# Will this change to a Trainium2 kernel pass its check?

The kernel runs 3 model parts in a row (siglip, confl, internlm) on the 8 cores of one Trainium2 chip. It is written with Tile and Bass and kept as a source tree under src/, which a build step joins into one file. The check builds it, runs it in the instruction-level simulator with the race detector on, and compares the outputs with a reference. The source before the change passes.

## The change

~~~diff
--- a/src/schedule.py
+++ b/src/schedule.py
@@ -17,43 +17,41 @@
     sg_attn.attention(e)
     sg_proj.residual_in(e)
     sg_ffn.prepare(e)
-    keep_warm(e, 6, 18)
+    keep_warm(e, 6, 4)
     e.stream.after(e.sg.mixr)
     cache.load_keys(e, range(0, 8))
     sg_proj.project(e)
     cf_load.vectors(e)
     il_load.vectors(e)
-    cf_load.rotary(e)
     e.stream.after(e.sg.hall1)
     cf_load.weights_qkv(e)
     cache.load_values(e, range(0, 2))
-    cache.load_keys(e, range(8, 10))
+    cache.load_keys(e, range(8, 11))
     cf_load.diagonals(e, range(0, 1))
-    keep_warm(e, 7, 1)
+    keep_warm(e, 7, 4)
     sg_ffn.up(e)
     cf_load.diagonals(e, range(1, 2))
     sg_ffn.down(e)
-    cf_ffn.prepare(e, "f1", e.cf.f1up, 6)
-    keep_warm(e, 6, 5)
+    cf_ffn.prepare(e, "f1", e.cf.f1up, 5)
+    cf_load.rotary(e)
     sg_ffn.total(e)
 def confl(e):
     cf_ffn.norm_first(e)
     cf_load.diagonals(e, range(2, 5))
-    cache.turn_keys(e, range(0, 5), by_act=True)
-    keep_warm(e, 5, 4)
+    cache.turn_keys(e, range(0, 4), by_act=True)
+    keep_warm(e, 5, 2)
     e.stream.after(e.cf.hall1)
     cf_load.weights_out(e)
     il_load.angles(e)
     cf_ffn.first(e)
     cf_qkv.prepare(e)
     cf_load.diagonals(e, range(5, 7))
-    cache.turn_keys(e, range(5, 8), by_act=True)
+    cache.turn_keys(e, range(4, 6), by_act=True)
     cf_ffn.total(e)
     cf_qkv.normed(e)
     cf_qkv.halo(e)
-    cache.turn_keys(e, range(8, 10), by_act=True)
+    cache.turn_keys(e, range(6, 11), by_act=True)
     cf_load.diagonals(e, range(7, 8))
-    keep_warm(e, 5, 4)
     e.stream.after(e.cf.hall1)
     cf_load.weights_pw1(e, 0)
     cf_load.weights_pw1(e, 1)
@@ -67,7 +65,7 @@
     sg_ffn.send(e)
     cf_proj.project(e)
     e.stream.after(e.cf.mixr)
-    cache.load_keys(e, range(10, 16))
+    cache.load_keys(e, range(11, 16))
     cf_load.weights_ffn2(e)
     sg_ffn.store(e)
     cf_qkv.release(e)
@@ -77,14 +75,14 @@
     conv.taps(e)
     conv.finish(e)
     cf_ffn.norm_second(e)
-    cache.turn_keys(e, range(10, 16))
+    cache.turn_keys(e, range(11, 16))
     il_qkv.merge(e, range(0, 5))
-    keep_warm(e, 5, 4)
+    keep_warm(e, 5, 2)
+    e.stream.after(e.cf.hall1)
+    cache.load_values(e, range(2, 3))
     last.ahead(e)
     il_qkv.merge(e, range(5, 8))
     last.ahead_down(e)
-    e.stream.after(e.cf.recvz)
-    cache.load_values(e, range(2, 3))
     last.others(e)
     last.norm_ahead(e)
     last.others_end(e)
~~~

## Review

The diff moves loads, regroups key turns and alters or drops warm-up calls inside src/schedule.py, and it gives only fragments of the order. Starting from the hunks themselves: what is the sequence of calls in lines 1-80 of src/schedule.py, and what stands around the moved cf_load.rotary, cache.load_keys and cache.turn_keys calls?

~~~text
$ cat -n src/schedule.py | sed -n '1,80p'
1	from src.common import consts
2	from src.common.order import keep_warm
3	from src.confl import attn as cf_attn, conv, ffn as cf_ffn, last, load as cf_load, out as cf_out, proj as cf_proj, qkv as cf_qkv
4	from src.internlm import attn as il_attn, cache, load as il_load, out as il_out, qkv as il_qkv
5	from src.siglip import attn as sg_attn, ffn as sg_ffn, load as sg_load, proj as sg_proj, qkv as sg_qkv
6	def siglip(e):
7	    sg_load.first(e)
8	    e.pid_dve = e.nc.vector.partition_id()
9	    keep_warm(e, 5, 12)
10	    sg_qkv.head(e)
11	    e.pid_pool = e.nc.gpsimd.partition_id()
12	    sg_load.weights(e)
13	    cf_load.weights_ffn1(e)
14	    cf_load.rows(e)
15	    il_load.rows(e)
16	    consts.edges(e)
17	    sg_attn.attention(e)
18	    sg_proj.residual_in(e)
19	    sg_ffn.prepare(e)
20	    keep_warm(e, 6, 18)
21	    e.stream.after(e.sg.mixr)
22	    cache.load_keys(e, range(0, 8))
23	    sg_proj.project(e)
24	    cf_load.vectors(e)
25	    il_load.vectors(e)
26	    cf_load.rotary(e)
27	    e.stream.after(e.sg.hall1)
28	    cf_load.weights_qkv(e)
29	    cache.load_values(e, range(0, 2))
30	    cache.load_keys(e, range(8, 10))
31	    cf_load.diagonals(e, range(0, 1))
32	    keep_warm(e, 7, 1)
33	    sg_ffn.up(e)
34	    cf_load.diagonals(e, range(1, 2))
35	    sg_ffn.down(e)
36	    cf_ffn.prepare(e, "f1", e.cf.f1up, 6)
37	    keep_warm(e, 6, 5)
38	    sg_ffn.total(e)
39	def confl(e):
40	    cf_ffn.norm_first(e)
41	    cf_load.diagonals(e, range(2, 5))
42	    cache.turn_keys(e, range(0, 5), by_act=True)
43	    keep_warm(e, 5, 4)
44	    e.stream.after(e.cf.hall1)
45	    cf_load.weights_out(e)
46	    il_load.angles(e)
47	    cf_ffn.first(e)
48	    cf_qkv.prepare(e)
49	    cf_load.diagonals(e, range(5, 7))
50	    cache.turn_keys(e, range(5, 8), by_act=True)
51	    cf_ffn.total(e)
52	    cf_qkv.normed(e)
53	    cf_qkv.halo(e)
54	    cache.turn_keys(e, range(8, 10), by_act=True)
55	    cf_load.diagonals(e, range(7, 8))
56	    keep_warm(e, 5, 4)
57	    e.stream.after(e.cf.hall1)
58	    cf_load.weights_pw1(e, 0)
59	    cf_load.weights_pw1(e, 1)
60	    cf_load.weights_pw2(e)
61	    cf_qkv.qkv(e)
62	    arrived = cf_attn.attention(e)
63	    cf_proj.window(e)
64	    sg_ffn.turned(e)
65	    keep_warm(e, 5, 6)
66	    arrived(hold=True)
67	    sg_ffn.send(e)
68	    cf_proj.project(e)
69	    e.stream.after(e.cf.mixr)
70	    cache.load_keys(e, range(10, 16))
71	    cf_load.weights_ffn2(e)
72	    sg_ffn.store(e)
73	    cf_qkv.release(e)
74	    conv.gate(e)
75	    il_load.weights_qkv(e)
76	    cf_ffn.prepare(e, "f2", e.cf.f2up, 0)
77	    conv.taps(e)
78	    conv.finish(e)
79	    cf_ffn.norm_second(e)
80	    cache.turn_keys(e, range(10, 16))
~~~

The hunks lie between lines 17 and 90 of src/schedule.py: cf_load.rotary moves from line 26 to after line 36, and the load of key 10 from line 70 to line 30. The import at line 4 names src/internlm/cache.py. What tiles do load_keys, turn_keys and load_values use, and on which engines?

~~~text
$ cat -n src/internlm/cache.py | sed -n '1,75p'
1	from src.common.order import aps, banks, sems
2	CHUNKS, RUN = 16, 8
3	def load_keys(e, chunks):
4	    past = e.ins["internlm_k_past"].rearrange("b o s e -> (b o s) e")
5	    for c in chunks:
6	        e.stream.whole((e.il.KT[c], past[c * 1024 : c * 1024 + 1024, :].rearrange("(p j) e -> p j e", j=RUN)))
7	def turn_keys(e, chunks, by_act=False):
8	    nc, A = e.nc, e.A
9	    pe, dv, ac = sems(e, "pe", "dv", "ac")
10	    for c in chunks:
11	        kt, bank = e.il.KT[c], 6 + c % 2
12	        on_act = by_act or c % 2
13	        who = ac if on_act else dv
14	        with e.tc.tile_critical(done={(pe, 1): aps(e.c.ident_b) + banks(e, bank), (who, 1): [kt[:], *banks(e, bank)]}):
15	            ps = A.bf(bank, 8, 128)
16	            for j in range(RUN):
17	                op = nc.tensor.transpose(ps[:, j, :], kt[:, j, :], e.c.ident_b[:])
18	            op.then_inc(pe, 1)
19	            dst = kt[:].rearrange("p b (j a) -> p j b a", j=RUN)
20	            src = ps.rearrange("p j (b a) -> p j b a", b=8)
21	            if on_act:
22	                nc.scalar.wait_ge(pe, 1)
23	                nc.scalar.copy(dst, src).then_inc(ac, 1)
24	            else:
25	                nc.vector.wait_ge(pe, 1)
26	                nc.vector.tensor_copy(dst, src).then_inc(dv, 1)
27	def load_values(e, chunks):
28	    past = e.ins["internlm_v_past"].rearrange("b o s e -> s (b o) e")
29	    e.stream.whole(*[(e.il.V[c], past[:, c * 32 : c * 32 + 32, :]) for c in chunks])
~~~

From the moved cf_load.rotary and the import at line 3 of src/schedule.py: what do rotary, diagonals and the vector loads in src/confl/load.py write, and into which tiles?

~~~text
$ cat -n src/confl/load.py | sed -n '1,75p'
1	from concourse import mybir
2	from src.common import consts
3	from src.common.order import aps, banks, sems
4	from src.common.stream import blocks
5	from src.confl.config import COL2, SCALE, TAPS, VEC, VEC2
6	OP = mybir.AluOpType
7	def rows(e):
8	    s, i = e.cf, e.ins
9	    e.stream.rows(s.rows, [(i["confl_" + n][:], 8, 128) for n in VEC])
10	    e.nc.gpsimd.memset(s.rows2[:], 0.0)
11	    e.stream.rows(s.rows2, [(i["confl_" + n][:], r, 128) for n, r in VEC2])
12	    e.stream.load(s.rows3, [(s.rows3[0:120, :], i["confl_taps"].rearrange("j (k p) -> (j k) p", p=128))])
13	    e.stream.load(s.cst, [(s.cst[:, n, :, :], i["confl_" + c].rearrange("(t p) f -> p t f", p=128)) for n, c in enumerate(("cos", "sin"))])
14	def vectors(e):
15	    nc, s = e.nc, e.cf
16	    consts.columns(e, 7, s.cols, s.rows, 128)
17	    consts.columns(e, 6, s.cols2, s.rows2, 34)
18	    consts.columns(e, 7, s.taps, s.rows3, 120)
19	    nc.vector.tensor_copy(s.b16[:], s.cols[:])
20	    b_q = s.cols2[:, COL2["b_q"] : COL2["b_q"] + 1]
21	    nc.vector.tensor_scalar(b_q, b_q, SCALE, None, op0=OP.mult)
22	def rotary(e):
23	    nc, s, A = e.nc, e.cf, e.A
24	    pe, dv, po = sems(e, "pe", "dv", "po")
25	    done = {(po, 2): aps(s.cst, s.rep), (pe, 2): aps(s.rep, e.c.ident_b) + banks(e, 6, 7), (dv, 2): aps(s.cos, s.sin) + banks(e, 6, 7)}
26	    with e.tc.tile_critical(done=done):
27	        for n, dst in enumerate((s.cos, s.sin)):
28	            for t in range(4):
29	                rep = s.rep[:, n, t, :].rearrange("p (q f) -> p q f", q=4)
30	                op = nc.gpsimd.tensor_copy(rep, s.cst[:, n, t, :].unsqueeze(1).to_broadcast([128, 4, 32]))
31	            op.then_inc(po, 1)
32	            nc.tensor.wait_ge(po, n + 1)
33	            for t in range(4):
34	                op = nc.tensor.transpose(A.bf(6 + n, 4, 128)[:, t, :], s.rep[:, n, t, :], e.c.ident_b[:])
35	            op.then_inc(pe, 1)
36	            nc.vector.wait_ge(pe, n + 1)
37	            nc.vector.tensor_copy(dst[:], A.bf(6 + n, 512)).then_inc(dv, 1)
38	def diagonals(e, blocks):
39	    nc, s, dv = e.nc, e.cf, e.sem["dv"]
40	    with e.tc.tile_critical(done={(dv, 1): aps(*[s.diag[k] for k in blocks], s.taps, e.c.ident_b)}):
41	        for k in blocks:
42	            for j in range(TAPS):
43	                op = nc.vector.tensor_scalar(s.diag[k][:, j, :], e.c.ident_b[:], s.taps[:, 8 * j + k : 8 * j + k + 1], None, op0=OP.mult)
44	        op.then_inc(dv, 1)
45	def weights_ffn1(e):
46	    s, i = e.cf, e.ins
47	    e.stream.whole((s.f1up, blocks(i["confl_w_f1up"])), (s.f1down, blocks(i["confl_w_f1down"])))
48	def weights_qkv(e):
49	    s, i = e.cf, e.ins
50	    e.stream.load(s.wqkv, [(s.wqkv[:, :, j * 128 : (j + 1) * 128], blocks(i["confl_w_" + n])) for j, n in enumerate("qkv")])
51	def weights_out(e):
52	    e.stream.whole((e.cf.wo, blocks(e.ins["confl_w_o"])))
53	def weights_pw1(e, half):
54	    w = (e.cf.pw1a, e.cf.pw1b)[half]
55	    e.stream.whole((w, blocks(e.ins["confl_w_pw1"])[:, 4 * half : 4 * half + 4, :]))
56	def weights_pw2(e):
57	    e.stream.whole((e.cf.pw2, blocks(e.ins["confl_w_pw2"])))
58	def weights_ffn2(e):
59	    s, i = e.cf, e.ins
60	    e.stream.whole((s.f2up, blocks(i["confl_w_f2up"])), (s.f2down, blocks(i["confl_w_f2down"])))
~~~

Lines 3-11 of cache.py showed that load_keys streams into e.il.KT[c], and turn_keys uses bank 6 + c % 2; lines 22-37 of load.py showed that rotary works through s.cst, s.rep, s.cos and s.sin on banks 6 and 7. The s there is e.cf. Where in src/confl/plan.py are these tiles placed, and who shares their bytes?

~~~text
$ cat -n src/confl/plan.py | sed -n '1,80p'
1	from src.common.arena import ACT, BF, CONST, F32, MID, W_A, W_B, W_C
2	from src.confl.config import K, W, WW
3	PLAN = {
4	    "rows": (MID + 8448, [128, 128], BF),
5	    "rows2": (CONST + 768, [128, 128], BF),
6	    "rows3": (MID + 8704, [128, 128], BF),
7	    "cst": (MID + 8960, [128, 2, 4, 32], BF),
8	    "rep": (MID + 9472, [128, 2, 4, 128], BF),
9	    "cols": (CONST + 2432, [128, 128], F32),
10	    "cols2": (CONST + 2944, [128, 36], F32),
11	    "b16": (CONST + 5664, [128, 128], BF),
12	    "taps": (CONST + 3104, [128, 120], F32),
13	    "cos": (CONST + 3584, [128, 512], BF),
14	    "sin": (CONST + 4608, [128, 512], BF),
15	    "f1up": (W_B, [128, K, 512], BF),
16	    "f1down": (W_B + 8192, [128, 4, 1024], BF),
17	    "wqkv": (W_C, [128, K, 384], BF),
18	    "wo": (W_C + 6144, [128, K, 1024], BF),
19	    "pw1a": (W_A + 16384, [128, 4, 2048], BF),
20	    "pw1b": (W_A + 32768, [128, 4, 2048], BF),
21	    "pw2": (W_B, [128, K, 1024], BF),
22	    "f2up": (W_C, [128, K, 512], BF),
23	    "f2down": (W_C + 8192, [128, 4, 1024], BF),
24	    **{f"diag{k}": (MID + 3840 * k, [128, 15, 128], BF) for k in range(8)},
25	    "xf": (ACT, [128, K, W], F32),
26	    "xb": (ACT + 2048, [128, K, W], F32),
27	    "cen": (ACT + 4096, [128, K, WW], F32),
28	    "sq": (ACT + 6592, [128, K, WW], BF),
29	    "h0": (ACT + 7840, [128, 4, W], BF),
30	    "h1": (ACT + 8352, [128, 4, W], BF),
31	    "hall0": (ACT + 9216, [128, 8, 4 * W], BF),
32	    "hall1": (ACT + 13312, [128, 8, 4 * W], BF),
33	    **{f"hid{m}": (ACT + 22528 + 1024 * m, [128, 512], BF) for m in range(4)},
34	    "rall": (ACT + 18432, [128, 8, W], F32),
35	    "xm": (ACT + 50432, [128, K, W], BF),
36	    "cb": (ACT + 51456, [128, K, W], BF),
37	    **{f"send{i}": (ACT + 27648 + 3072 * i, [128, 8, 192 if i < 2 else 128], BF) for i in range(3)},
38	    **{f"recv{i}": (ACT + 36864 + 3072 * i, [128, 8, 192 if i < 2 else 128], BF) for i in range(3)},
39	    "hs": (ACT + 20480, [128, K, 14], F32),
40	    "halo": (ACT + 22528, [128, 10, K, 14], F32),
41	    "qraw": (ACT + 27648, [128, 2, 512], BF),
42	    "k": (ACT + 29696, [128, 512], BF),
43	    "q0": (ACT + 30720, [128, 512], BF),
44	    "q1": (ACT + 48416, [128, 512], BF),
45	    "t1": (ACT + 31744, [128, 2, 512], BF),
46	    "t2": (ACT + 36864, [128, 2, 512], BF),
47	    "v": (ACT + 40960, [128, 4, 2, 65], BF),
48	    "P": (ACT + 9216, [128, 5, 512], BF),
49	    "small": (ACT + 20928, [128, 64], F32),
50	    "PT": (ACT + 31744, [128, 2, 4, 526], BF),
51	    "mixs": (ACT + 42016, [78, 8, 128], BF),
52	    "vT": (ACT + 44064, [128, 512], BF),
53	    "mixr": (ACT + 45088, [78, 8, 128], BF),
54	    "mixT": (ACT + 21184, [128, K, WW], BF),
55	    "xw": (ACT + 31744, [128, K, WW], F32),
56	    "xa": (ACT + 34240, [128, K, WW], F32),
57	    "sig": (ACT + 36736, [128, K, WW], F32),
58	    "u": (ACT + 39232, [128, K, WW], BF),
59	    "cv": (ACT + 27648, [128, K, W], F32),
60	    "hn0": (ACT + 29696, [128, 4, W], BF),
61	    "hn1": (ACT + 30208, [128, 4, W], BF),
62	    "us": (ACT + 40480, [128, K, W], BF),
63	    "xaw": (ACT + 22528, [128, K, WW], BF),
64	    "cbw": (ACT + 23776, [128, K, WW], BF),
65	    "hw0": (ACT + 25024, [128, 4, WW], BF),
66	    "hw1": (ACT + 25664, [128, 4, WW], BF),
67	    "recvx": (W_B, [128, 8, 64], F32),
68	    "recvz": (W_B + 2048, [128, 8, 128], BF),
69	    "xs": (MID + 2048, [128, 8, 64], F32),
70	    "sendz": (MID + 4096, [128, 8, 128], BF),
71	    **{f"hidz{m}": (MID + 6144 + 256 * m, [128, 128], BF) for m in range(4)},
72	    "xz": (MID + 7168, [128, K, 16], F32),
73	    "cenz": (MID + 7680, [128, K, 16], F32),
74	    "cgz": (MID + 29696, [128, K, 16], F32),
75	    "sqz": (MID + 30208, [128, K, 16], BF),
76	    "yz": (MID + 30464, [128, K, 16], BF),
77	    "xmz": (ACT + 46080, [128, K, 16], BF),
78	    "xbz": (ACT + 46336, [128, K, 16], F32),
79	    "yT": (ACT + 25600, [128, K, W], BF),
80	    "yn": (ACT + 48224, [128, 512], BF),
~~~

From e.il.KT and e.il.V in cache.py lines 6 and 29 and from cf.rep, cst, hall1 and recvz: at which offsets and in which files are the KT, V, hall1, recvz and f1up tiles set?

~~~text
$ grep -rnE '\bKT\b|\bV\b|hall1|recvz|\brep\b|\bcst\b|f1up|mixr' src
src/schedule.py:21:    e.stream.after(e.sg.mixr)
src/schedule.py:27:    e.stream.after(e.sg.hall1)
src/schedule.py:36:    cf_ffn.prepare(e, "f1", e.cf.f1up, 6)
src/schedule.py:44:    e.stream.after(e.cf.hall1)
src/schedule.py:57:    e.stream.after(e.cf.hall1)
src/schedule.py:69:    e.stream.after(e.cf.mixr)
src/schedule.py:86:    e.stream.after(e.cf.recvz)
src/internlm/attn.py:16:            op = nc.tensor.matmul(ps[:, :, b], lhsT=s.KT[b // 8][:, b % 8, :], rhs=s.qT[:, :, b], start=True, stop=True)
src/internlm/attn.py:22:        done[pe.at()] = aps(*s.KT, s.qT, s.st, c.ident_f) + banks(e, 1, 2)
src/internlm/attn.py:56:            op = nc.tensor.matmul(ps[:, :, b], lhsT=s.V[b // 32][:, b % 32, :], rhs=s.PT[:, :, b], start=False, stop=True, skip_group_check=True)
src/internlm/attn.py:70:        done[pe.at()] = aps(s.pb, s.vb, s.pdiag, s.PT, *s.V, c.ident_b) + banks(e, 0, 3)
src/internlm/plan.py:1:from src.common.arena import BF, CONST, F32, KT, MID, W_A, W_B, W_C
src/internlm/plan.py:10:    **{f"KT{c}": (KT + 2048 * c, [128, 8, 128], BF) for c in range(16)},
src/internlm/plan.py:11:    **{f"V{c}": (W_A + 8192 * c, [128, 32, 128], BF) for c in range(4)},
src/internlm/cache.py:6:        e.stream.whole((e.il.KT[c], past[c * 1024 : c * 1024 + 1024, :].rearrange("(p j) e -> p j e", j=RUN)))
src/internlm/cache.py:11:        kt, bank = e.il.KT[c], 6 + c % 2
src/internlm/cache.py:29:    e.stream.whole(*[(e.il.V[c], past[:, c * 32 : c * 32 + 32, :]) for c in chunks])
src/common/arena.py:10:KT = 96832
src/confl/proj.py:17:    used = {"src": [s.mixr, s.mixT], "x": [s.xw], "cols": [s.cols2], "out": [s.xa], "copy": [s.xaw]}
src/confl/proj.py:19:    proj.project(e, K, WW, s.wo, s.xw, s.xa, s.xaw, [0, 1, 2, 3], used, recv=s.mixr[:].rearrange("p r f -> p (r f)"), bias=bv, src=s.mixT)
src/confl/config.py:6:    "confl_w_f1up": (None, 8), "confl_b_f1up": (8,), "confl_w_f1down": (8, None),
src/confl/config.py:12:VEC2 = (("b_pw1", 16), ("b_v", 8), ("b_f1up", 4), ("b_f2up", 4), ("b_q", 1), ("b_k", 1))
src/confl/config.py:13:COL2 = {"b_pw1": 0, "b_v": 16, "b_f1up": 24, "b_f2up": 28, "b_q": 32, "b_k": 33, "b_vln": 34}
src/confl/last.py:37:        done[pe.at()] = aps(s.f2up, s.hall0, s.hall1) + banks(e, 0, 1, 2, 3, 4, 7)
src/confl/last.py:77:    e.X.scatter(s.recvz[:], s.sendz[:])
src/confl/last.py:126:        done[pe.at()] = aps(s.f2up, s.f2down, s.hall1, *s.hid) + banks(e, 0, 1, 2, 3, 5, 6, 7)
src/confl/last.py:141:            op = nc.tensor.matmul(A.f32(4, 128), lhsT=c.ident_b[:], rhs=s.recvz[:, r, :], start=r == 0, stop=r == 7)
src/confl/last.py:145:        done[pe.at()] = aps(s.recvz)
src/confl/attn.py:35:    return e.X.scattered(s.mixr[:], s.mixs[:])
src/confl/plan.py:7:    "cst": (MID + 8960, [128, 2, 4, 32], BF),
src/confl/plan.py:8:    "rep": (MID + 9472, [128, 2, 4, 128], BF),
src/confl/plan.py:15:    "f1up": (W_B, [128, K, 512], BF),
src/confl/plan.py:32:    "hall1": (ACT + 13312, [128, 8, 4 * W], BF),
src/confl/plan.py:53:    "mixr": (ACT + 45088, [78, 8, 128], BF),
src/confl/plan.py:68:    "recvz": (W_B + 2048, [128, 8, 128], BF),
src/confl/plan.py:84:ARRIVALS = ("mixr", "hall0", "hall1", "rall", "recv0", "recv1", "recv2", "recvx", "recvz", "halo", "zall", "yall")
src/confl/ffn.py:27:    s, b = e.cf, COL2["b_f1up"]
src/confl/ffn.py:28:    f.up(e, s.hall, s.rall, K, s.f1up, FF, s.cols2[:, b : b + 4], AF.Silu, s.hid, [s.cols2])
src/confl/load.py:13:    e.stream.load(s.cst, [(s.cst[:, n, :, :], i["confl_" + c].rearrange("(t p) f -> p t f", p=128)) for n, c in enumerate(("cos", "sin"))])
src/confl/load.py:25:    done = {(po, 2): aps(s.cst, s.rep), (pe, 2): aps(s.rep, e.c.ident_b) + banks(e, 6, 7), (dv, 2): aps(s.cos, s.sin) + banks(e, 6, 7)}
(58 lines in all)
~~~

src/confl/plan.py put cst at MID + 8960 and rep at MID + 9472, above diag0 and diag1 and inside diag2 at MID + 7680; V2 in src/internlm/plan.py line 11 shares W_A + 16384 with pw1a. Hazards: a siglip tile on cst or rep, a tile on KT10 now loaded early, pw1a read late. Which tiles of all plans lie in MID, KT and W_A, and where are pw1a, pw1b used?

~~~text
$ grep -rnE 'MID|\bKT\b|W_A|W_B|W_C|pw1a|pw1b|^ACT|^CONST' src
src/internlm/attn.py:16:            op = nc.tensor.matmul(ps[:, :, b], lhsT=s.KT[b // 8][:, b % 8, :], rhs=s.qT[:, :, b], start=True, stop=True)
src/internlm/attn.py:22:        done[pe.at()] = aps(*s.KT, s.qT, s.st, c.ident_f) + banks(e, 1, 2)
src/internlm/plan.py:1:from src.common.arena import BF, CONST, F32, KT, MID, W_A, W_B, W_C
src/internlm/plan.py:2:OLD = W_A + 32768
src/internlm/plan.py:4:    "rows": (MID + 11520, [128, 128], BF),
src/internlm/plan.py:9:    "wo": (W_C + 16384, [128, 16, 256], BF),
src/internlm/plan.py:10:    **{f"KT{c}": (KT + 2048 * c, [128, 8, 128], BF) for c in range(16)},
src/internlm/plan.py:11:    **{f"V{c}": (W_A + 8192 * c, [128, 32, 128], BF) for c in range(4)},
src/internlm/plan.py:12:    "z": (MID + 2048, [128, 8, 128], BF),
src/internlm/plan.py:13:    "sq": (MID + 4096, [128, 8, 128], BF),
src/internlm/plan.py:14:    "rowsz": (MID + 6144, [128, 1024], BF),
src/internlm/plan.py:29:    "yall": (W_B + 4096, [128, 8, 256], BF),
src/internlm/plan.py:30:    **{f"w{k}": (W_B + 8192 + 1024 * k, [128, 512], BF) for k in range(8)},
src/internlm/plan.py:31:    "tmp": (MID + 25600, [128, 2, 512], F32),
src/internlm/cache.py:6:        e.stream.whole((e.il.KT[c], past[c * 1024 : c * 1024 + 1024, :].rearrange("(p j) e -> p j e", j=RUN)))
src/internlm/cache.py:11:        kt, bank = e.il.KT[c], 6 + c % 2
src/common/arena.py:6:CONST = 0
src/common/arena.py:7:W_A = 6144
src/common/arena.py:8:W_B = 55872
src/common/arena.py:9:W_C = 72256
src/common/arena.py:10:KT = 96832
src/common/arena.py:11:MID = 129600
src/common/arena.py:12:ACT = 160320
src/confl/plan.py:1:from src.common.arena import ACT, BF, CONST, F32, MID, W_A, W_B, W_C
src/confl/plan.py:4:    "rows": (MID + 8448, [128, 128], BF),
src/confl/plan.py:6:    "rows3": (MID + 8704, [128, 128], BF),
src/confl/plan.py:7:    "cst": (MID + 8960, [128, 2, 4, 32], BF),
src/confl/plan.py:8:    "rep": (MID + 9472, [128, 2, 4, 128], BF),
src/confl/plan.py:15:    "f1up": (W_B, [128, K, 512], BF),
src/confl/plan.py:16:    "f1down": (W_B + 8192, [128, 4, 1024], BF),
src/confl/plan.py:17:    "wqkv": (W_C, [128, K, 384], BF),
src/confl/plan.py:18:    "wo": (W_C + 6144, [128, K, 1024], BF),
src/confl/plan.py:19:    "pw1a": (W_A + 16384, [128, 4, 2048], BF),
src/confl/plan.py:20:    "pw1b": (W_A + 32768, [128, 4, 2048], BF),
src/confl/plan.py:21:    "pw2": (W_B, [128, K, 1024], BF),
src/confl/plan.py:22:    "f2up": (W_C, [128, K, 512], BF),
src/confl/plan.py:23:    "f2down": (W_C + 8192, [128, 4, 1024], BF),
src/confl/plan.py:24:    **{f"diag{k}": (MID + 3840 * k, [128, 15, 128], BF) for k in range(8)},
src/confl/plan.py:67:    "recvx": (W_B, [128, 8, 64], F32),
src/confl/plan.py:68:    "recvz": (W_B + 2048, [128, 8, 128], BF),
(63 lines in all)
~~~

From e.stream.after in src/schedule.py, e.stream.whole in cache.py and load.py, and the import at line 4 of load.py: how does src/common/stream.py issue, order and gate the loads, and what does after wait for?

~~~text
$ cat -n src/common/stream.py | sed -n '1,70p'
1	RINGS = {"sync": 16, "scalar": 2, "gpsimd": 2}
2	class Stream:
3	    def __init__(self, tc):
4	        self.tc, self.turn = tc, dict.fromkeys(RINGS, 0)
5	        self.ring = {q: [tc.alloc_semaphore(f"load_{q}{i}") for i in range(n)] for q, n in RINGS.items()}
6	    def load(self, tile, parts, queue="sync"):
7	        sem = self.ring[queue][self.turn[queue] % RINGS[queue]]
8	        self.turn[queue] += 1
9	        with self.tc.tile_critical(done={(sem, 16 * len(parts)): [tile[:]]}):
10	            for out, src in parts:
11	                getattr(self.tc.nc, queue).dma_start(out=out, in_=src).then_inc(sem, 16)
12	    def whole(self, *items, queue="sync"):
13	        for tile, src in items:
14	            self.load(tile, [(tile[:], src)], queue)
15	    def rows(self, rows, parts):
16	        at, items = 0, []
17	        for vec, n, w in parts:
18	            items.append((rows[at : at + n, 0:w], vec.rearrange("(a b) -> a b", b=w)))
19	            at += n
20	        self.load(rows, items)
21	    def after(self, tile):
22	        sync = self.tc.nc.sync
23	        sync.keepalive_nop([sync.lower_ap(tile[:])])
24	def blocks(ap):
25	    return ap.rearrange("(k p) f -> p k f", p=128)
~~~

From keep_warm at line 2 of src/schedule.py and sems, aps, banks in load.py line 3: which bank does keep_warm write, with which count, and how are the done counts and semaphore names declared in src/common/order.py?

~~~text
$ cat -n src/common/order.py | sed -n '1,75p'
1	from concourse import mybir
2	AF = mybir.ActivationFunctionType
3	SEMS = {
4	    "pe": "PE", "ss": "PE scores", "tt": "PE turned", "pv": "PE mixes", "fp": "PE fill",
5	    "dv": "DVE", "mx": "DVE maxima", "ev": "DVE evacuations", "mo": "DVE mixes",
6	    "ac": "ACT", "pp": "ACT exponentials", "ea": "ACT evacuations", "fe": "ACT fill",
7	    "po": "Pool",
8	}
9	def allocate(tc):
10	    return {n: tc.alloc_semaphore(n) for n in SEMS}
11	def sems(e, *names):
12	    return [e.sem[n] for n in names]
13	class Count:
14	    def __init__(self, sem):
15	        self.sem, self.n = sem, 0
16	    def __call__(self, op):
17	        op.then_inc(self.sem, 1)
18	        self.n += 1
19	        return self.n
20	    def at(self, n=None):
21	        return (self.sem, self.n if n is None else n)
22	    def behind(self, engine):
23	        engine.wait_ge(self.sem, self.n)
24	        return self(engine.nop())
25	def counts(e, *names):
26	    return [Count(e.sem[n]) for n in names]
27	def table(e, func):
28	    return e.nc.scalar.activation(e.c.scrap[:, 1:2], e.c.scrap[:, 0:1], func)
29	def busy(e, bank, n):
30	    ones = e.c.ones_b
31	    for _ in range(n):
32	        op = e.nc.tensor.matmul(e.A.f32(bank, 512), lhsT=ones[:], rhs=ones[:, 0:1].to_broadcast([128, 512]), start=True, stop=True)
33	    return op
34	def keep_warm(e, bank, n, ahead=()):
35	    pe = e.sem["pe"]
36	    with e.tc.tile_critical(done={(pe, 1): [e.c.ones_b[:], *aps(*ahead), *banks(e, bank)]}):
37	        for w in ahead:
38	            op = e.nc.tensor.matmul(e.A.f32(bank, 512), lhsT=e.c.ones_b[:], rhs=w[:], start=True, stop=True)
39	        if n:
40	            op = busy(e, bank, n)
41	        op.then_inc(pe, 1)
42	def aps(*tensors):
43	    return [t[:] for t in tensors]
44	def banks(e, *numbers):
45	    return [e.A.bank[b][:] for b in numbers]
~~~

No answer yet on siglip, since the list broke off at 39 of 63 lines; stream.py line 23 showed after as a Sync nop reading a tile, and order.py line 36 showed keep_warm closing with pe at 1. V2 now loads before last.ahead. From src/confl/last.py in the grep: do last.ahead and ahead_down read pw1a, pw1b or W_A bytes, and which semaphores do they hold?

~~~text
$ cat -n src/confl/last.py | sed -n '1,80p'
1	from concourse import mybir
2	from src.common import ffn as f
3	from src.common.norm import over, spread
4	from src.common.order import aps, banks, counts, table
5	from src.confl.config import COL2, D, K, W
6	from src.confl.ffn import vec
7	OP, AF = mybir.AluOpType, mybir.ActivationFunctionType
8	OTHERS = 6
9	N = OTHERS * 64
10	N16 = 16
11	SUMS = (4, 5, 6)
12	def up(e, m, half, out, blocks):
13	    s = e.cf
14	    for k in range(4):
15	        w, rhs = s.f2up[:, 4 * half + k, m * 128 : (m + 1) * 128], s.hall[half][:, blocks, k * 64 : (k + 1) * 64]
16	        first = half + k == 0 and (blocks.start == 0 or m % 2 == 0)
17	        op = e.nc.tensor.matmul(out, lhsT=w, rhs=rhs, start=first, stop=4 * half + k == K - 1, skip_group_check=True)
18	    return op
19	def bias(e, m):
20	    b = COL2["b_f2up"] + m
21	    return e.cf.cols2[:, b : b + 1]
22	def ahead(e):
23	    nc, s, A = e.nc, e.cf, e.A
24	    pe, dv, ac = counts(e, "pe", "dv", "ac")
25	    hidden, z, o = [A.f32(b, 2, 2, 64)[:, i] for b in (4, 7) for i in range(2)], slice(OTHERS, 8), slice(0, OTHERS)
26	    rs = s.rall[:].rearrange("p r t -> p (r t)")[:, N:512]
27	    done = {}
28	    with e.tc.tile_critical(done=done):
29	        for m in range(4):
30	            up(e, m, 0, hidden[m], z)
31	        for m in range(2):
32	            up(e, m, 0, A.f32(m, OTHERS, 64), o)
33	        made = [pe(up(e, m, 1, hidden[m], z)) for m in range(4)]
34	        for m in range(2, 4):
35	            op = up(e, m, 0, A.f32(m, OTHERS, 64), o)
36	        pe(op)
37	        done[pe.at()] = aps(s.f2up, s.hall0, s.hall1) + banks(e, 0, 1, 2, 3, 4, 7)
38	        for i, bank in enumerate((4, 7)):
39	            part = A.f32(bank, 2, 128)
40	            nc.vector.wait_ge(pe.sem, made[2 * i + 1])
41	            nc.scalar.wait_ge(dv.sem, dv(nc.vector.tensor_tensor(part, part, rs.unsqueeze(1).to_broadcast([128, 2, 128]), OP.mult)))
42	            for m in (2 * i, 2 * i + 1):
43	                ac(nc.scalar.activation(s.hidz[m][:], part[:, m % 2, :], AF.Silu, bias=bias(e, m)))
44	                done[ac.at()] = aps(s.hidz[m])
45	        done[dv.at()] = aps(s.rall) + banks(e, 4, 7)
46	        done[ac.at()] += aps(s.cols2) + banks(e, 4, 7)
47	def ahead_down(e):
48	    nc, s, A = e.nc, e.cf, e.A
49	    pe, dv, ac = counts(e, "pe", "dv", "ac")
50	    done = {}
51	    with e.tc.tile_critical(done=done):
52	        for k in range(4):
53	            for m in range(8):
54	                op = nc.tensor.matmul(
55	                    A.f32(5 + m // 4, 4, 128)[:, m % 4, :], lhsT=s.f2down[:, k, m * 128 : (m + 1) * 128], rhs=s.hidz[k][:],
56	                    start=k == 0 and m % 4 == 0, stop=k == 3, skip_group_check=True,
57	                )
58	                if k == 3 and m % 4 == 3:
59	                    pe(op)
60	        done[pe.at()] = aps(s.f2down, *s.hidz) + banks(e, 5, 6)
61	        out = s.sendz[:].rearrange("p c (m a j) -> p m a c j", m=8, a=2)
62	        for i in range(2):
63	            src = A.f32(5 + i, 4, 2, 8, 8)
64	            if i:
65	                nc.scalar.wait_ge(pe.sem, pe.n)
66	                for m in range(4):
67	                    op = nc.scalar.copy(out[:, 4 + m], src[:, m])
68	                ac(op)
69	            else:
70	                nc.vector.wait_ge(pe.sem, pe.n - 1)
71	                for m in range(4):
72	                    op = nc.vector.tensor_copy(out[:, m], src[:, m])
73	                dv(op)
74	        done[dv.at()] = aps(s.sendz) + banks(e, 5)
75	        done[ac.at()] = aps(s.sendz) + banks(e, 6)
76	    nc.gpsimd.tensor_copy(s.xbz[:].rearrange("p m (a j) -> p a m j", a=2), s.recvx[:, OTHERS:8, :].rearrange("p a (m j) -> p a m j", m=K))
77	    e.X.scatter(s.recvz[:], s.sendz[:])
78	class Piece:
79	    def __init__(self, e, i, pe):
80	        self.e, self.i, self.pe, self.full = e, i, pe, []
~~~

From the MID and KT names in src/common/arena.py and the truncated plan list: which siglip tiles lie in MID, KT, W_A, W_B and W_C, so that cst or rep, kept longer, or KT10, loaded earlier, could meet one?

~~~text
$ grep -rnE 'MID|\bKT\b|W_A|W_B|W_C|pw1|\bBF\]?\)|F32\)|import' src/siglip/plan.py
1:from src.common.arena import ACT, BF, CONST, F32, KT, MID, W_A, W_B
2:from src.siglip.config import K, W
4:    "rows": (KT + 27648, [128, 128], BF),
5:    "cols": (CONST + 1824, [128, 72], F32),
6:    "b16": (CONST + 5920, [128, 9], BF),
7:    "wqkv": (W_A, [128, 3, K, 144], BF),
8:    "wo": (W_A + 7776, [128, K, 1152], BF),
9:    "wup": (W_A + 28512, [128, K, 538], BF),
10:    "wdown": (W_A + 38208, [128, 5, 1152], BF),
11:    **{f"xin{t}": (KT + 2304 * t, [128, 1152], BF) for t in range(4)},
12:    "xn": (KT + 9216, [128, 4, 1152], BF),
13:    "hT": (KT + 18432, [128, K, 512], BF),
14:    **{n: (ACT + 27648 + 1024 * i, [128, 512], BF) for i, n in enumerate(("q0", "q1", "k0", "k1"))},
15:    "v": (ACT + 31744, [128, 4, 2, 73], BF),
16:    "P": (KT + 9216, [128, 5, 512], BF),
17:    "PT": (ACT + 36000, [128, 2, 4, 512], BF),
18:    "small": (ACT + 51584, [128, 64], F32),
19:    "top": (ACT + 51840, [128, 16], F32),
20:    "mixs": (ACT + 44512, [64, 8, 144], BF),
21:    "mixr": (ACT + 46816, [64, 8, 144], BF),
22:    "xo": (ACT + 49120, [64, 1152], BF),
23:    "mixT": (ACT, [128, K, W], BF),
24:    "ga16": (ACT + 51424, [128, 2, K], BF),
25:    "ga": (ACT + 51488, [128, 2, K], F32),
26:    "x1": (ACT + 1152, [128, K, W], F32),
27:    "xb": (ACT + 3456, [128, K, W], F32),
28:    "rall": (ACT + 5760, [128, 8, W], F32),
29:    "sq": (ACT + 8064, [128, K, W], BF),
30:    "hall0": (ACT + 9216, [128, 8, 4 * W], BF),
31:    "hall1": (ACT + 13312, [128, 8, 5 * W], BF),
32:    "h0": (ACT + 18432, [128, 4, W], BF),
33:    "h1": (ACT + 18944, [128, 5, W], BF),
34:    **{f"hid{m}": (ACT + 19584 + 1024 * m, [128, 512], BF) for m in range(5)},
35:    "xm": (ACT + 24704, [128, K, W], BF),
36:    **{f"send{i}": (ACT + 27648 + 3072 * i, [128, 8, 192], BF) for i in range(3)},
37:    **{f"recv{i}": (ACT + 36864 + 3072 * i, [128, 8, 192], BF) for i in range(3)},
38:    "yT": (ACT + 47264, [128, K, W], BF),
39:    "yn": (ACT + 49280, [128, 576], BF),
40:    "yall": (ACT + 9216, [128, 8, 576], BF),
~~~

From pw1a and V2 sharing W_A + 16384, and cos and sin in load.py line 37: where are the pw1 tiles, s.cos, s.sin, s.cst and s.rep used over the tree?

~~~text
$ grep -rnE 'pw1|s\.cos|s\.sin|s\.cst|s\.rep\b|def (prepare|total|down|up|norm|gather)|hold=' src
src/schedule.py:58:    cf_load.weights_pw1(e, 0)
src/schedule.py:59:    cf_load.weights_pw1(e, 1)
src/schedule.py:66:    arrived(hold=True)
src/internlm/load.py:9:    e.stream.whole(*[(t, e.ins["internlm_" + n][:, :].to_broadcast([128, 64])) for n, t in (("cos", s.cos), ("sin", s.sin))])
src/internlm/qkv.py:60:        for t, tab in ((s.t1, s.cos), (s.t2, s.sin)):
src/internlm/qkv.py:72:        done[dv.at()] = aps(s.qT, s.t2, s.cos, s.sin) + banks(e, 0, 3)
src/common/ffn.py:6:def up(e, halls, rs, K, w, width, bias, func, hid, used):
src/common/ffn.py:30:def down(e, hid, width, w, send, recv):
src/common/ffn.py:60:def total(e, recv, scale, xb, outs, used):
src/common/exchange.py:10:    def gather(self, every, mine, hold=False):
src/common/exchange.py:15:        return lambda hold=False: self.cc.wait_inc(sem, inc, acquire=[every], block_collective=hold)
src/common/exchange.py:23:        return lambda hold=False: self.cc.wait_inc(sem, inc, acquire=[recv], block_collective=hold)
src/confl/config.py:12:VEC2 = (("b_pw1", 16), ("b_v", 8), ("b_f1up", 4), ("b_f2up", 4), ("b_q", 1), ("b_k", 1))
src/confl/config.py:13:COL2 = {"b_pw1": 0, "b_v": 16, "b_f1up": 24, "b_f2up": 28, "b_q": 32, "b_k": 33, "b_vln": 34}
src/confl/last.py:12:def up(e, m, half, out, blocks):
src/confl/last.py:132:def norm_ahead(e):
src/confl/last.py:173:    e.X.gather(s.zall[:], s.yz[:].rearrange("p m t -> p (m t)"), hold=True)
src/confl/last.py:195:    def total(self):
src/confl/plan.py:19:    "pw1a": (W_A + 16384, [128, 4, 2048], BF),
src/confl/plan.py:20:    "pw1b": (W_A + 32768, [128, 4, 2048], BF),
src/confl/conv.py:16:        (pe, 4): aps(s.pw1a, s.pw1b, s.hw0, s.hw1, s.rows2, e.c.ident_b) + banks(e, 0, 1, 2, 3), (ac, 2): aps(s.sig) + banks(e, 0, 2),
src/confl/conv.py:27:                            lhsT = (s.pw1a, s.pw1b)[half][:, k, m * 128 : (m + 1) * 128]
src/confl/ffn.py:8:def prepare(e, n, up, bank):
src/confl/ffn.py:13:def normed(e, n, x, xm, src):
src/confl/ffn.py:20:def total(e):
src/confl/ffn.py:23:def norm_first(e):
src/confl/ffn.py:30:def norm_second(e):
src/confl/ffn.py:36:    arrived(hold=True)
src/confl/load.py:13:    e.stream.load(s.cst, [(s.cst[:, n, :, :], i["confl_" + c].rearrange("(t p) f -> p t f", p=128)) for n, c in enumerate(("cos", "sin"))])
src/confl/load.py:25:    done = {(po, 2): aps(s.cst, s.rep), (pe, 2): aps(s.rep, e.c.ident_b) + banks(e, 6, 7), (dv, 2): aps(s.cos, s.sin) + banks(e, 6, 7)}
src/confl/load.py:27:        for n, dst in enumerate((s.cos, s.sin)):
src/confl/load.py:29:                rep = s.rep[:, n, t, :].rearrange("p (q f) -> p q f", q=4)
src/confl/load.py:30:                op = nc.gpsimd.tensor_copy(rep, s.cst[:, n, t, :].unsqueeze(1).to_broadcast([128, 4, 32]))
src/confl/load.py:34:                op = nc.tensor.transpose(A.bf(6 + n, 4, 128)[:, t, :], s.rep[:, n, t, :], e.c.ident_b[:])
src/confl/load.py:53:def weights_pw1(e, half):
src/confl/load.py:54:    w = (e.cf.pw1a, e.cf.pw1b)[half]
src/confl/load.py:55:    e.stream.whole((w, blocks(e.ins["confl_w_pw1"])[:, 4 * half : 4 * half + 4, :]))
src/confl/qkv.py:14:def prepare(e):
src/confl/qkv.py:19:def normed(e):
src/confl/qkv.py:31:        (dv, 5): aps(s.k), (dv, 8): aps(s.q0), (dv, 9): aps(s.q1), (dv, 10): aps(s.rall, s.qraw, s.t1, s.t2, s.cos, s.sin) + banks(e, 3, 4, 5, 6, 7),
(48 lines in all)
~~~

src/siglip/plan.py showed tiles in ACT, CONST, KT and W_A, none in MID; its hT on KT + 18432 meets KT10. In the printed list, conv.py line 27 reads pw1a, and last.ahead reads f2up. Open: rotary on banks 6 and 7, and prepare on bank 5, between sg_ffn.down and total. From f.up at ffn.py line 28: which banks do down and total in src/common/ffn.py declare, and do any stay live between?

~~~text
$ cat -n src/common/ffn.py | sed -n '1,80p'
1	from concourse import mybir
2	from src.common.order import aps, banks, sems, table
3	OP, AF = mybir.AluOpType, mybir.ActivationFunctionType
4	def tiles(n):
5	    return [(a, min(128, n - a)) for a in range(0, n, 128)]
6	def up(e, halls, rs, K, w, width, bias, func, hid, used):
7	    nc, A = e.nc, e.A
8	    pe, dv, ac = sems(e, "pe", "dv", "ac")
9	    ms, cut = tiles(width), K // 2
10	    done = {
11	        (pe, len(ms)): aps(w, *halls) + banks(e, *range(len(ms))), (dv, len(ms)): aps(rs) + banks(e, *range(len(ms))),
12	        (ac, len(ms)): aps(*used) + banks(e, *range(len(ms))),
13	    }
14	    for m, t in enumerate(hid):
15	        done[(ac, m + 1)] = [*done.get((ac, m + 1), []), t[:]]
16	    with e.tc.tile_critical(done=done):
17	        for i, (a, b) in enumerate(((0, cut), (cut, K))):
18	            for m, (f, n) in enumerate(ms):
19	                ps = A.f32(m, 8, 64)[0:n]
20	                for k in range(a, b):
21	                    rhs = halls[i][:, :, (k - a) * 64 : (k - a + 1) * 64]
22	                    op = nc.tensor.matmul(ps, lhsT=w[:, k, f : f + n], rhs=rhs, start=k == 0, stop=k == K - 1)
23	                if i:
24	                    op.then_inc(pe, 1)
25	                    nc.vector.wait_ge(pe, m + 1)
26	                    nc.vector.tensor_tensor(ps, ps, rs[0:n], OP.mult).then_inc(dv, 1)
27	                    nc.scalar.wait_ge(dv, m + 1)
28	                    nc.scalar.activation(hid[m][0:n, :], A.f32(m, 512)[0:n], func, bias=bias[0:n, m : m + 1]).then_inc(ac, 1)
29	    e.X.grant("hall", *halls, rs)
30	def down(e, hid, width, w, send, recv):
31	    nc, A = e.nc, e.A
32	    pe, dv, ac = sems(e, "pe", "dv", "ac")
33	    ks, m = tiles(width), 0
34	    for i, piece in enumerate(send):
35	        n = piece.shape[2] // 64
36	        bank = [(0 if i % 2 else 5) + j for j in range(n)]
37	        done = {
38	            (pe, n): aps(w, *hid) + banks(e, *bank),
39	            (dv, (n + 1) // 2): aps(piece), (ac, n // 2): aps(piece),
40	            (dv, (n + 1) // 2 + 1): banks(e, *bank[0::2]), (ac, n // 2 + 1): banks(e, *bank[1::2]),
41	        }
42	        with e.tc.tile_critical(done=done):
43	            for j in range(n):
44	                for k, (_, rows) in enumerate(ks):
45	                    op = nc.tensor.matmul(A.f32(bank[j], 512), lhsT=w[0:rows, k, m * 128 : (m + 1) * 128], rhs=hid[k][0:rows, :], start=k == 0, stop=k == len(ks) - 1)
46	                op.then_inc(pe, 1)
47	                dst, src = piece[:, :, j * 64 : (j + 1) * 64], A.f32(bank[j], 8, 64)
48	                if j % 2:
49	                    nc.scalar.wait_ge(pe, j + 1)
50	                    nc.scalar.copy(dst, src).then_inc(ac, 1)
51	                else:
52	                    nc.vector.wait_ge(pe, j + 1)
53	                    nc.vector.tensor_copy(dst, src).then_inc(dv, 1)
54	                m += 1
55	            for engine, sem, last in ((nc.vector, dv, (n + 1) // 2), (nc.scalar, ac, n // 2)):
56	                engine.wait_ge(sem, last)
57	                engine.nop().then_inc(sem, 1)
58	        e.X.claim(f"recv{i}")
59	        e.X.scatter(recv[i][:], piece[:])
60	def total(e, recv, scale, xb, outs, used):
61	    nc, c, A = e.nc, e.c, e.A
62	    pe, dv, ac = sems(e, "pe", "dv", "ac")
63	    bank, n = [3, 4, 0][: len(recv)], len(recv)
64	    done = {(pe, n): aps(c.ident_b, *recv) + banks(e, *bank), (dv, len(outs) * n): aps(*outs[1:], *used) + banks(e, *bank), (ac, 1): aps(c.scrap)}
65	    done.setdefault((dv, len(outs) * (n - 1) + 1), []).extend(aps(outs[0]))
66	    with e.tc.tile_critical(done=done):
67	        table(e, AF.Sqrt).then_inc(ac, 1)
68	        m = 0
69	        for i, piece in enumerate(recv):
70	            size = piece.shape[2] // 64
71	            for r in range(8):
72	                op = nc.tensor.matmul(A.f32(bank[i], size * 64), lhsT=c.ident_b[:], rhs=piece[:, r, :], start=r == 0, stop=r == 7)
73	            op.then_inc(pe, 1)
74	            nc.vector.wait_ge(pe, i + 1)
75	            for o in outs:
76	                nc.vector.scalar_tensor_tensor(o[:, m : m + size, :], A.f32(bank[i], size, 64), scale, xb[:, m : m + size, :], op0=OP.mult, op1=OP.add).then_inc(dv, 1)
77	            m += size
78	def sums(e, recv, bank):
79	    for b, piece in zip(bank, recv):
80	        for r in range(8):
~~~

Lines 36 and 40 of src/common/ffn.py declare the banks of each down piece with its copies, and line 63 gives total banks 3, 4 and 0; down leaves no value for total in banks 5, 6 or 7. Still unread: the body of prepare, the exchange, the norm before hall1 and the Tile rules on load semaphore reuse.

## Verdict

1. The change moves rotary to between sg_ffn.down and total, loads KT10 earlier, regroups key turns, loads V2 before last.ahead, and alters warm-up.
2. rep (plan.py line 8) spans MID + 9472 to MID + 11520; cst ends at 9472. diag0 and diag1 end at MID + 7680; diag2 overlaps both, but is still built after rotary (schedule.py line 41). siglip/plan.py places nothing in MID. This point is closed.
3. cos and sin are declared in confl/qkv.py line 31, in a block issued after the new place. This point is closed.
4. Rotary declares banks 6 and 7 (load.py line 25). Down copies out of its banks inside its criticals (ffn.py lines 36-57); total uses 3, 4 and 0 (line 63). This point is closed. prepare moves to bank 5; its body was unread, so it is only likely harmless.
5. KT10 at KT + 20480 overlaps siglip hT, as KT9 does at KT + 18432; likely its last reader ended in the siglip attention phase. Ranges 0-4, 4-6, 6-11 and 11-16 turn each key once, after its load.
6. V2 overlaps pw1a, the heaviest risk. conv.py line 27 reads it in the gate phase, before the new load; last.ahead and ahead_down read f2up and f2down. Overwrite order likely comes from the tile declarations in conv.py line 16.
7. The Sync nop on hall1, reuse of the 16 load semaphores, and the exchange stay open, weighed as unlikely to block, since producers precede consumers in program order.

Forecast: passes.

## The check

~~~text
tile_stack_siglip_confl_internlm.py: 37 modules, 1965 lines
Relative error of output 0 in the simulator: 3.684e-03
Relative error of output 1 in the simulator: 5.353e-03
Relative error of output 2 in the simulator: 6.357e-03
1 passed
~~~

## What the pass rests on

The changed kernel passed, with relative errors of 3.684e-03, 5.353e-03 and 6.357e-03, but the pass does not say which order carries it. The moved rotary must precede the block that overwrites its source: cst at MID + 8960 lies inside diag2, which spans MID + 7680 to MID + 11520. What happens when rotary is issued after that block?

Program order guards cst: rotary (load.py line 30) must read it before diagonals(range(2, 5)) builds diag2 over the same bytes. The patch moves just the rotary call behind that build. Pool should then read cst at bytes last written by the DVE through diag2, since Tile likely orders overlapping accesses in program order and has no reason to reject this sequence. The failure should be a bad read reported on cst at the Pool copy, before any output comparison.

~~~diff
--- a/src/schedule.py
+++ b/src/schedule.py
@@ -33,11 +33,11 @@
     cf_load.diagonals(e, range(1, 2))
     sg_ffn.down(e)
     cf_ffn.prepare(e, "f1", e.cf.f1up, 5)
-    cf_load.rotary(e)
     sg_ffn.total(e)
 def confl(e):
     cf_ffn.norm_first(e)
     cf_load.diagonals(e, range(2, 5))
+    cf_load.rotary(e)
     cache.turn_keys(e, range(0, 4), by_act=True)
     keep_warm(e, 5, 2)
     e.stream.after(e.cf.hall1)
~~~

Bad read: the build should succeed, then the simulator should stop at the Pool tensor_copy of src/confl/load.py line 30, likely reporting cst as potentially conflicting with diag2.

~~~text
tile_stack_siglip_confl_internlm.py: 37 modules, 1965 lines
E   concourse.bass_interp.WorkerFailure: Worker process crashed during simulation: 1 (exit code 1), 2 (exit code 1), 3 (exit code 1), 5 (exit code 1), 7 (exit code 1), 8 (exit code 1)
E   Worker 1 raised RuntimeError: Attempt to read data for sbuf tensor timed_kernel/cf_cst_158 (id: 71) accessed memory that's potentially conflicting with
E     - timed_kernel/cf_diag2_177 (debug: Some(OpDebugInfo(OpDebugInfoData { op_name: None, tensorizer_id: None, filename: Some("tile_stack_siglip_confl_internlm.py"), lineno: Some(30), bass_funcname: Some("common_arena__Arena.place"), kernel_name: Some("test_tile_stack_siglip_confl_internlm:timed_kernel"), 
E    [len(self.mem_ids) = 216]
E   caused by RuntimeError: in instruction I-1634: OpDebugInfo(OpDebugInfoData { op_name: None, tensorizer_id: None, filename: Some("tile_stack_siglip_confl_internlm.py"), lineno: Some(1173), bass_funcname: Some("confl_load__rotary"), kernel_name: Some("test_tile_stack_siglip_confl_internlm:timed_kernel"), 
E   (The other workers' errors are in this exception's `raised`, and on stderr.)
1 failed
~~~

## Why

The changed kernel passed. In src/schedule.py it issues cf_load.rotary between cf_ffn.prepare and sg_ffn.total, still ahead of cf_load.diagonals(range(2, 5)). In src/confl/plan.py, cst covers MID + 8960 to MID + 9472, and diag2 covers MID + 7680 to MID + 11520, so building diag2 overwrites the source that rotary copies into rep. With rotary moved behind that build and nothing else altered, worker 1 raised a read error in confl_load__rotary, naming cf_cst as potentially conflicting with cf_diag2. That run bears out this order alone; the runs do not isolate the earlier KT10 load, the regrouped key turns, the earlier V2 load over pw1a or the altered warm-ups. In these runs, rotary issued before the diag2 build held, and rotary issued directly after it failed on reading cst.

Read before the verdict: src/schedule.py:1-80, src/internlm/cache.py:1-75, src/confl/load.py:1-75, src/confl/plan.py:1-80, src/common/stream.py:1-70, src/common/order.py:1-75, src/confl/last.py:1-80, src/common/ffn.py:1-80.
